# Will this change to a Trainium2 kernel pass its check?

The kernel runs 3 model parts in a row (pe, gru, lumina) on the 8 cores of one Trainium2 chip. It is written with Tile and Bass and kept as a source tree under src/, which a build step joins into one file. The check builds it, runs it in the instruction-level simulator with the race detector on, and compares the outputs with a reference. The source before the change passes.

## The change

~~~diff
--- a/src/common/banks.py
+++ b/src/common/banks.py
@@ -25,7 +25,6 @@
     ("turn_x", (5,), "gru_out", "l_in", ()),
     ("turn_n", (6, 0), "gru_out", "l_in", ("rows1_late",)),
     ("angles", (7,), "l_in", "l_in", ()),
-    ("warm_in", (2,), "l_in", "l_in", ()),
     ("pack", (0, 1, 2), "l_qkv", "l_qkv", ()),
     ("mean", (3, 4, 5), "l_qkv", "l_qkv", ()),
     ("l_v", (6, 7), "l_qkv", "l_qkv", ()),
@@ -37,7 +36,7 @@
     ("part", (0, 1, 2, 6), "l_wo", "l_wo", ()),
     ("sum", (7, 0), "l_wo", "l_wo", ("part",)),
     ("l_norm", (3, 4), "l_wo", "l_wo", ()),
-    ("rows1_early", (3, 4), "l_wo", "l_wo", ("l_norm",)),
+    ("rows1_early", (2, 3), "gru_out", "gru_out", ()),
     ("warm_wo2", (5,), "l_wo", "l_wo", ()),
     ("gate", (0, 2), "l_ff", "l_ff", ()),
     ("gated", (1, 6), "l_ff", "l_ff", ()),
--- a/src/gru/layer.py
+++ b/src/gru/layer.py
@@ -27,5 +27,5 @@
     steps.run(k, g, entry.spread, entry.last, between)
     tables.use(k, tables.ATTENTION)
     late = output.rows(k, g, 4, 2, banks.of("rows1_late")[0], [(k.dve, g.mul_n[5])], sb.g_y1[:, 1])
-    return g, late, lambda: output.rows(k, g, 0, 4, banks.of("rows1_early")[0], [(k.dve, k.dve.n), (k.act, k.act.n)], sb.g_y1[:, 0])
+    return g, late, lambda: output.rows(k, g, 0, 4, banks.of("rows1_early")[0], [(k.act, g.sig_z[5]), (k.act, g.sig_z[4])], sb.g_y1[:, 0])
 
--- a/src/lumina/layer.py
+++ b/src/lumina/layer.py
@@ -1,7 +1,4 @@
-from src.common import banks, tables
-from src.common.warm import warm
 from src.lumina import attention, enter, load, mlp, mod, output, project
-BANK_SPARE = banks.of("warm_in")
 def prefetch_early(k):
     for key, out, in_ in load.projection_weights(k):
         k.stream.push(key, out, in_, [(k.pe, k.up_done[7])])
@@ -14,11 +11,10 @@
         self.batch, self.mark = enter.load_angles(k), None
     def make(self, k):
         self.mark = enter.tables(k, self.batch)
-def heads(k, angles, ones):
-    warm(k, BANK_SPARE, 8)
-    h = enter.spread(k, mod.gains(k))
-    turns, v = project.run(k, h, angles, ones)
-    return output.partials(k, attention.run(k, turns, v))
+def project_heads(k, angles, ones):
+    return project.run(k, enter.spread(k, mod.gains(k)), angles, ones)
+def weigh_heads(k, turns, v):
+    output.partials(k, attention.run(k, turns, v))
 def middle(k, x):
     return output.finish(k, x)
 
--- a/src/lumina/plan.py
+++ b/src/lumina/plan.py
@@ -58,10 +58,12 @@
     ("l_y", V0 + 29696, (P, 12, 32), BF, "l_down", "end"),
     ("l_yn", V0 + 30464, (32, 1536), BF, "l_down", "end"),
 )
-MIDDLE_USE = (
-    "k_mats", "k_eps", "pe_y0", "g_w_o", "g_hC", "g_b_o", "g_y1", "l_mod", "l_g2", "l_recv", "l_x2", "l_xT", "l_x2b", "l_c", "l_sq2", "l_rstd",
-    "l_h2", "l_h2all",
+PROJECT_USE = (
+    "k_mats", "k_eps", "v_cols", "pe_y0", "pe_y0n", "g_w_o", "g_hC", "g_b_o", "g_y1", "l_angn", "l_angx", "l_cosT", "l_sinT", "l_mod", "l_g1",
+    "l_g2", "l_nall", "l_hT", "l_w_qkv", "l_sq", "l_ln", "l_rs", "l_qg", "l_t1", "l_t2", "l_qa", "l_ka", "l_va",
 )
+HEADS_USE = ("k_mats", "k_minus", "l_qa", "l_ka", "l_va", "l_m2", "l_PT", "l_lnr", "l_rl", "l_mix", "l_w_o", "l_send", "l_recv")
+MIDDLE_USE = ("k_mats", "k_eps", "l_mod", "l_g2", "l_recv", "l_x2", "l_xT", "l_x2b", "l_c", "l_sq2", "l_rstd", "l_h2", "l_h2all")
 TAIL_USE = (
     "k_mats", "l_mod", "l_recv", "l_x2", "l_h2all", "l_w_gate", "l_w_up", "l_w_down", "l_sg", "l_hid", "l_send", "l_c2", "l_y", "l_yn",
 )
--- a/src/pe/plan.py
+++ b/src/pe/plan.py
@@ -40,7 +40,7 @@
     ("pe_h2", A0 + 15360, (P, 8, 160), BF, "wo", "up"),
     ("pe_rstd", A0 + 17920, (P, 2, 160), F32, "wo", "wo"),
     ("pe_hid", A0 + 29184, (P, 32, 160), BF, "up", "down"),
-    ("pe_y0", A0 + 19200, (P, 8, 160), BF, "down", "l_wo"),
-    ("pe_y0n", A0 + 21760, (P, 2, 1024), BF, "down", "gru_out"),
+    ("pe_y0", A0 + 19200, (P, 8, 160), BF, "down", "l_in"),
+    ("pe_y0n", A0 + 21760, (P, 2, 1024), BF, "down", "l_qkv"),
 )
 
--- a/src/schedule.py
+++ b/src/schedule.py
@@ -1,7 +1,8 @@
 from concourse import mybir
-from src.common import tables
+from src.common import banks, tables
 from src.common.results import Rows
 from src.common.sections import passage, trunk
+from src.common.warm import warm
 from src.gru import layer as gru
 from src.lumina import enter, plan
 from src.lumina import layer as lumina
@@ -19,26 +20,28 @@
         angles = lumina.Angles(k)
         g, late, early = gru.run(k, entry, [lambda: None, lambda: lumina.prefetch_late(k)])
         x = enter.norm_and_send(k, g, late)
+    with passage(k, "project", plan.PROJECT_USE, (y0, y1)):
         ones = enter.blank(k)
         wide, narrow = mlp.rows(k, y)
+        first = early()[1]
         k.pe.after(k.dve, narrow)
         angles.make(k)
         k.x.arrived(k.pool, enter.NALL[1])
+        y1.send(k, 64, 32, sb.g_y1[0:32, 1], (k.act, late[1]))
+        y1.send(k, 0, 64, sb.g_y1[0:64, 0], (k.act, first))
         y0.send(k, 0, 128, sb.pe_y0n[:, 0], (k.act, wide))
         y0.send(k, 128, 32, sb.pe_y0n[0:32, 1], (k.dve, narrow))
-        lumina.heads(k, angles.mark, ones)
-        y0.arrived(k, k.sp)
-    with passage(k, "middle", plan.MIDDLE_USE, (y1,)):
+        turns, v = lumina.project_heads(k, angles.mark, ones)
+        for out in (y1, y0):
+            out.arrived(k, k.sp)
+    y1.store(k, k.outs[1], 6, 0)
+    y0.store(k, k.outs[0], 10, 0)
+    with passage(k, "heads", plan.HEADS_USE):
+        lumina.weigh_heads(k, turns, v)
+    with passage(k, "middle", plan.MIDDLE_USE):
         x2 = lumina.middle(k, x)
-        first = early()[1]
-        k.x.arrived(k.pool, "h2b")
-        y1.send(k, 64, 32, sb.g_y1[0:32, 1], (k.act, late[1]))
-        y1.send(k, 0, 64, sb.g_y1[0:64, 0], (k.act, first))
+        warm(k, banks.of("warm_wo2"), 12)
         tables.use(k, tables.SILU)
-        y1.arrived(k, k.sp)
-        k.x.arrived(k.sp, "h2b")
-    y0.store(k, k.outs[0], 10, 0)
-    y1.store(k, k.outs[1], 6, 0)
     with passage(k, "tail", plan.TAIL_USE, (y2,)):
         mlp_of_lumina.run(k, x2, lambda cols, ready: y2.send(k, 0, 32, sb.l_yn[:, cols], ready, cols=cols))
         k.x.departed(k.pool, k.x.sent)
~~~

## Review

The diff moves the bank row rows1_early from banks 3 and 4 in stage l_wo to banks 2 and 3 in stage gru_out, and drops warm_in. Which other rows of src/common/banks.py hold banks 2 and 3 in gru_out and l_in?

~~~text
$ cat -n src/common/banks.py | sed -n '1,75p'
1	from src.common.stages import STAGES
2	ROWS = (
3	    ("tile", (0, 1), "start", "qkv", ()),
4	    ("q", (2,), "start", "qkv", ()),
5	    ("k", (3,), "start", "qkv", ()),
6	    ("pair", (4, 5), "start", "qkv", ()),
7	    ("v", (6,), "start", "qkv", ()),
8	    ("spare", (7,), "start", "qkv", ()),
9	    ("max", (0, 1, 2, 3), "qkv", "att", ("tile", "q", "k")),
10	    ("score", (4, 5), "att", "att", ()),
11	    ("out", (6, 7), "att", "att", ()),
12	    ("own", (2, 3), "wo", "wo", ()),
13	    ("wo", (0, 1, 2, 3), "wo", "wo", ("own",)),
14	    ("norm", (4, 5), "wo", "wo", ()),
15	    ("mod", (7,), "wo", "up", ()),
16	    ("warm_wo", (6,), "wo", "wo", ()),
17	    ("up", (0, 1, 2, 3, 6, 7, 4, 5), "up", "up", ("mod",)),
18	    ("down", (0, 1, 2, 3), "down", "down", ()),
19	    ("rows0", (4, 7), "gru_out", "gru_out", ()),
20	    ("gate_a", (0, 1), "gru", "gru", ()),
21	    ("gate_b", (2, 3), "gru", "gru", ()),
22	    ("state", (5, 6), "down", "gru", ()),
23	    ("warm_gru", (7,), "gru", "gru", ()),
24	    ("rows1_late", (0, 1), "gru_out", "gru_out", ()),
25	    ("turn_x", (5,), "gru_out", "l_in", ()),
26	    ("turn_n", (6, 0), "gru_out", "l_in", ("rows1_late",)),
27	    ("angles", (7,), "l_in", "l_in", ()),
28	    ("warm_in", (2,), "l_in", "l_in", ()),
29	    ("pack", (0, 1, 2), "l_qkv", "l_qkv", ()),
30	    ("mean", (3, 4, 5), "l_qkv", "l_qkv", ()),
31	    ("l_v", (6, 7), "l_qkv", "l_qkv", ()),
32	    ("l_score", (0, 1, 2), "l_att", "l_att", ()),
33	    ("l_max", (3, 4, 5), "l_att", "l_att", ()),
34	    ("l_out", (3, 4, 5), "l_att", "l_att", ("l_max",)),
35	    ("l_row", (6, 7), "l_att", "l_att", ()),
36	    ("warm_att", (7,), "l_att", "l_att", ("l_row",)),
37	    ("part", (0, 1, 2, 6), "l_wo", "l_wo", ()),
38	    ("sum", (7, 0), "l_wo", "l_wo", ("part",)),
39	    ("l_norm", (3, 4), "l_wo", "l_wo", ()),
40	    ("rows1_early", (3, 4), "l_wo", "l_wo", ("l_norm",)),
41	    ("warm_wo2", (5,), "l_wo", "l_wo", ()),
42	    ("gate", (0, 2), "l_ff", "l_ff", ()),
43	    ("gated", (1, 6), "l_ff", "l_ff", ()),
44	    ("part2", (3, 4, 5, 7), "l_down", "l_down", ()),
45	    ("sum2", (0, 6), "l_down", "l_down", ()),
46	    ("rows2", (1, 2), "l_down", "l_down", ()),
47	)
48	def checked(rows):
49	    stage, table = STAGES.index, {}
50	    for i, (name, banks, first, last, _) in enumerate(rows):
51	        for other, others, a, b, _ in rows[:i]:
52	            meet = stage(first) <= stage(b) and stage(a) <= stage(last) and set(banks) & set(others)
53	            assert not meet or other in rows[i][4], (other, name)
54	        table[name] = banks
55	    return table
56	TABLE = checked(ROWS)
57	def of(name):
58	    banks = TABLE[name]
59	    return banks[0] if len(banks) == 1 else banks
~~~

In src/common/banks.py the table has no other row on banks 2 and 3 in gru_out, nor in l_in once warm_in goes; gate_b holds them in gru, pack and mean in l_qkv. The diff gives new waits to the closure that gru.run returns, and src/schedule.py calls it as early(). What does output.rows of src/gru, named in that hunk, wait for and read?

~~~text
$ cat -n src/gru/output.py | sed -n '1,60p'
1	from src.common.names import P
2	from src.gru.config import FIRST_BLOCK, KC, SEQ
3	def rows(k, g, first, steps, bank, free, out):
4	    nc, sb = k.nc, k.sb
5	    n, x0 = steps * SEQ, SEQ * (FIRST_BLOCK + first)
6	    ps = sb.bank(bank, 2)[0:n]
7	    for line, mark in free:
8	        k.pe.after(line, mark)
9	    k.pe.after(k.dve, g.compact[first + steps - 1])
10	    for i in range(8):
11	        k.stream.wait(k.pe, f"g_w_o{i}")
12	    marks = []
13	    for at, width in ((0, 512), (512, 256)):
14	        cols = slice(at, at + width)
15	        for c in range(KC):
16	            lhs = sb.g_hC[:, c, first : first + steps].rearrange("p s b -> p (s b)")
17	            nc.tensor.matmul(ps[:, cols], lhsT=lhs, rhs=sb.g_w_o[:, c, cols], start=(c == 0), stop=False)
18	        for c in range(at // P, (at + width) // P):
19	            nc.tensor.matmul(ps[:, c * P : (c + 1) * P], lhsT=sb.pe_y0[:, c, x0 : x0 + n], rhs=sb.k_ident[:, :], start=False, stop=False)
20	        inst = nc.tensor.matmul(ps[:, cols], lhsT=sb.k_ones[0:1, 0:n], rhs=sb.g_b_o[:, cols], start=False, stop=True)
21	        k.act.after(k.pe, k.pe.mark(inst))
22	        marks.append(k.act.mark(nc.scalar.copy(out[0:n, cols], ps[:, cols])))
23	    return marks
~~~

The same hunk of src/gru/layer.py replaces the waits on k.dve.n and k.act.n with g.sig_z[5] and g.sig_z[4]. Which function calls in the code around that hunk produce sig_z and mul_n?

~~~text
$ cat -n src/gru/layer.py | sed -n '1,35p'
1	from src.common import banks, tables
2	from src.common.lines import Batch
3	from src.gru import load, output, state, steps
4	from src.gru.config import KC
5	def prefetch(k):
6	    up = k.up_done
7	    for items, mark in ((load.input_weights(k), up[0]), (load.recurrent_weights(k), up[3]), (load.output_weights(k), up[5])):
8	        for key, out, in_ in items:
9	            k.stream.push(key, out, in_, [(k.pe, mark)])
10	def small_loads(k, free):
11	    batch = Batch(k.tc, "gru_small")
12	    for line, mark in free:
13	        k.pool.after(line, mark)
14	    load.small(k, batch)
15	    return batch
16	class Entry:
17	    def __init__(self, k, small):
18	        self.k, self.g, self.small, self.spread = k, steps.Steps(), small, None
19	    def chunk(self, c, mark):
20	        if c == 0:
21	            steps.first_state(self.k, self.g, self.small)
22	        if c < KC:
23	            self.spread = state.spread_input(self.k, c, mark)
24	        self.last = mark
25	def run(k, entry, between=()):
26	    sb, g = k.sb, entry.g
27	    steps.run(k, g, entry.spread, entry.last, between)
28	    tables.use(k, tables.ATTENTION)
29	    late = output.rows(k, g, 4, 2, banks.of("rows1_late")[0], [(k.dve, g.mul_n[5])], sb.g_y1[:, 1])
30	    return g, late, lambda: output.rows(k, g, 0, 4, banks.of("rows1_early")[0], [(k.dve, k.dve.n), (k.act, k.act.n)], sb.g_y1[:, 0])
~~~

output.rows writes two banks from bank 2 with the PE after the given marks and g.compact[3], reads g_hC, pe_y0, g_w_o and g_b_o, and copies on ACT; layer.py passes the Steps object g to steps.run. In src/gru/steps.py, which engine last reads gate_b, and which mark does sig_z[4] or sig_z[5] give?

~~~text
$ cat -n src/gru/steps.py | sed -n '1,80p'
1	from src.common import banks
2	from src.common.names import ACT, ALU
3	from src.common.warm import warm
4	from src.gru import state
5	from src.gru.config import EACH, GROUPS, KC, STEPS
6	BANKS_A, BANKS_B, BANK_SPARE = banks.of("gate_a"), banks.of("gate_b"), banks.of("warm_gru")
7	GATES = {"r": slice(0, 1), "z": slice(1, 2), "r n": slice(0, 3, 2), "z n": slice(1, 3)}
8	class Steps:
9	    def __init__(self):
10	        self.sig_z, self.mul_n, self.copied, self.turned, self.heads, self.tails = {}, {}, {}, {}, {}, {}
11	        self.new, self.compact = {}, {}
12	def products(k, lhs, w, gates, out, start, bias=None):
13	    nc, cols = k.nc, GATES[gates]
14	    n = EACH * len(range(3)[cols])
15	    for c in range(KC):
16	        by_gate = w[:, c].rearrange("p (g n) -> p g n", g=3)
17	        for j in range(GROUPS):
18	            rhs = by_gate[:, cols, EACH * j : EACH * (j + 1)]
19	            inst = nc.tensor.matmul(out[32 * j : 32 * j + 32, 0:n], lhsT=lhs[:, c], rhs=rhs, start=start and c == 0, stop=c == KC - 1, skip_group_check=True)
20	    if bias is not None:
21	        by_gate = bias.rearrange("p (g n) -> p g n", g=3)
22	        for j in range(GROUPS):
23	            rhs = by_gate[:, cols, EACH * j : EACH * (j + 1)]
24	            inst = nc.tensor.matmul(out[32 * j : 32 * j + 32, 0:n], lhsT=k.sb.k_ones[0:1, 0:32], rhs=rhs, start=False, stop=True, skip_group_check=True)
25	    return k.pe.mark(inst)
26	def input_r(k, g, s):
27	    sb = k.sb
28	    k.pe.after(k.dve, g.mul_n.get(s - 2))
29	    products(k, sb.g_xT[:, :, s], sb.g_w_in, "r", sb.bank(BANKS_A[s % 2]), True, sb.g_b_in[:, :])
30	def input_zn(k, g, s):
31	    sb = k.sb
32	    k.pe.after(k.act, g.sig_z.get(s - 2))
33	    return products(k, sb.g_xT[:, :, s], sb.g_w_in, "z n", sb.bank(BANKS_B[s % 2]), True, sb.g_b_in[:, :])
34	def keep_xn(k, g, s, mark):
35	    sb = k.sb
36	    k.act.after(k.pe, mark)
37	    k.act.after(k.dve, g.new.get(s - 2))
38	    g.copied[s] = k.act.mark(k.nc.scalar.copy(sb.g_xn[:, s % 2], sb.bank(BANKS_B[s % 2])[:, EACH : 2 * EACH]))
39	def state_part(k, g, s):
40	    sb, h = k.sb, k.sb.g_hT[:, :, s]
41	    k.pe.after(k.act, g.heads[s])
42	    k.pe.after(k.dve, g.tails[s])
43	    first = products(k, h, sb.g_w_back, "r n", sb.bank(BANKS_A[s % 2]), False)
44	    k.pe.after(k.act, g.copied[s])
45	    return first, products(k, h, sb.g_w_back, "z", sb.bank(BANKS_B[s % 2]), False)
46	def gates(k, g, s, marks):
47	    nc, sb = k.nc, k.sb
48	    a, b = sb.bank(BANKS_A[s % 2]), sb.bank(BANKS_B[s % 2])
49	    old = sb.g_h[:, s % 2]
50	    k.act.after(k.pe, marks[0])
51	    sig_r = k.act.mark(nc.scalar.activation(out=sb.g_r[:, :], in_=a[:, 0:EACH], func=ACT.Sigmoid))
52	    k.act.after(k.pe, marks[1])
53	    k.act.after(k.dve, g.new.get(s - 1))
54	    g.sig_z[s] = k.act.mark(nc.scalar.activation(out=sb.g_z[:, :], in_=b[:, 0:EACH], func=ACT.Sigmoid))
55	    k.dve.after(k.act, sig_r)
56	    g.mul_n[s] = k.dve.chain(nc.vector.tensor_mul(sb.g_t[:, :], sb.g_r[:, :], a[:, EACH : 2 * EACH]))
57	    k.act.after(k.dve, k.dve.mark(nc.vector.tensor_add(sb.g_t[:, :], sb.g_t[:, :], sb.g_xn[:, s % 2])))
58	    tanh = k.act.mark(nc.scalar.activation(out=sb.g_n[:, :], in_=sb.g_t[:, :], func=ACT.Tanh))
59	    k.dve.after(k.act, tanh)
60	    k.dve.chain(nc.vector.tensor_sub(sb.g_u[:, :], old, sb.g_n[:, :]))
61	    k.dve.after(k.act, g.sig_z[s])
62	    k.dve.chain(nc.vector.tensor_mul(sb.g_u[:, :], sb.g_u[:, :], sb.g_z[:, :]))
63	    k.dve.after(k.pe, g.turned[s])
64	    return k.dve.mark(nc.vector.tensor_add(sb.g_hb[:, :], sb.g_n[:, :], sb.g_u[:, :]))
65	def keep_state(k, g, s):
66	    sb = k.sb
67	    g.new[s] = k.dve.mark(k.nc.vector.tensor_add(sb.g_h[:, (s + 1) % 2], sb.g_n[:, :], sb.g_u[:, :]))
68	    k.act.after(k.dve, g.new[s])
69	    k.dve.after(k.dve, g.new[s])
70	def first_state(k, g, small):
71	    small.done(k.dve)
72	    small.done(k.pe)
73	    first = k.dve.mark(k.nc.vector.tensor_copy(k.sb.g_h[:, 0], k.sb.g_hb[:, :]))
74	    g.turned[0], g.heads[0], g.tails[0] = state.turn(k, 0, [])
75	    k.dve.after(k.dve, first)
76	def run(k, g, spread, y_last, between):
77	    for i in range(2):
78	        k.stream.wait(k.pe, f"g_w_in{i}")
79	    k.pe.after(k.dve, spread)
80	    k.pe.after(k.dve, y_last)
~~~

Readers of the gate_b banks in src/gru/steps.py are the ACT copy (line 38) and the ACT sigmoid (line 54), so the marks sig_z[4] and sig_z[5] of the two parities close that side. The rows then sit in banks 2 and 3, which pack and mean take. In src/lumina/project.py, which the hunk of lumina/layer.py calls, what do the first PE writes wait for?

~~~text
$ cat -n src/lumina/project.py | sed -n '1,75p'
1	from src.common import banks, norm, rope, vectors
2	from src.common.names import ACT, ALU, P
3	from src.lumina.config import KC, ORDER, TILES, TOKENS
4	BANKS, BANKS_MEAN, BANKS_V = banks.of("pack"), banks.of("mean"), banks.of("l_v")
5	LOADS = (("l_qkv0",), ("l_qkv1",), ("l_qkv2", "l_qkv3"))
6	def packs(sb):
7	    low, high = slice(0, 64), slice(64, 128)
8	    return (
9	        ("lumina_gq", [(low, sb.l_qa[0:64, 0]), (high, sb.l_qa[0:64, 1])]),
10	        ("lumina_gk", [(low, sb.l_ka[0:64, 0]), (high, sb.l_ka[0:64, 1])]),
11	        ("lumina_gqk", [(low, sb.l_qa[0:64, 2]), (high, sb.l_ka[0:64, 2])]),
12	    )
13	def product(k, i, h):
14	    nc, sb = k.nc, k.sb
15	    ps = sb.bank(BANKS[i])[:, 0:TOKENS]
16	    for key in LOADS[i]:
17	        k.stream.wait(k.pe, key)
18	    for j, c in enumerate(ORDER):
19	        k.pe.after(*h[j])
20	        inst = nc.tensor.matmul(ps, lhsT=sb.l_w_qkv[:, c, i * P : (i + 1) * P], rhs=sb.l_hT[:, c], start=(j == 0), stop=(j == KC - 1))
21	    raw = k.pe.mark(inst)
22	    k.act.after(k.pe, raw)
23	    return raw, k.act.mark(nc.scalar.activation(out=sb.l_sq[:, i], in_=ps, func=ACT.Square))
24	def head_norm(k, i, raw, square, gain):
25	    nc, sb = k.nc, k.sb
26	    ms = sb.bank(BANKS_MEAN[i])[:, 0:TOKENS]
27	    k.pe.after(k.act, square)
28	    mean = k.pe.mark(nc.tensor.matmul(ms, lhsT=sb.k_head[:, :], rhs=sb.l_sq[:, i], start=True, stop=True))
29	    m = norm.root(k, BANKS_MEAN[i], TOKENS, mean, 1, sb.k_eps[:, 1:2], sb.l_ln[:, i], sb.l_rs[:, i])
30	    k.dve.after(k.pe, raw)
31	    k.dve.after(k.act, m)
32	    return k.dve.mark(nc.vector.scalar_tensor_tensor(out=sb.l_qg[:, i], in0=sb.bank(BANKS[i])[:, 0:TOKENS], scalar=vectors.col(k, gain), in1=sb.l_rs[:, i], op0=ALU.mult, op1=ALU.mult))
33	def values(k, t, h):
34	    nc, sb = k.nc, k.sb
35	    ps = sb.bank(BANKS_V[t])[:, 0:192]
36	    k.stream.wait(k.pe, "l_qkv4")
37	    for c in range(KC):
38	        inst = nc.tensor.matmul(ps, lhsT=sb.l_hT[:, c, t * P : (t + 1) * P], rhs=sb.l_w_qkv[:, c, 384:576], start=(c == 0), stop=(c == KC - 1))
39	    k.act.after(k.pe, k.pe.mark(inst))
40	    for head in range(3):
41	        at = 64 * (head % 2)
42	        inst = nc.scalar.copy(sb.l_va[:, t, head, at : at + 64], ps[:, 64 * head : 64 * head + 64])
43	    return k.act.mark(inst)
44	def run(k, h, tables, ones):
45	    sb = k.sb
46	    raws, squares, turns = {}, {}, {}
47	    plan = packs(sb)
48	    k.pe.after(k.act, tables)
49	    raws[0], squares[0] = product(k, 0, h)
50	    raws[1], squares[1] = product(k, 1, h)
51	    normed = {0: head_norm(k, 0, raws[0], squares[0], plan[0][0])}
52	    raws[2], squares[2] = product(k, 2, h)
53	    normed[1] = head_norm(k, 1, raws[1], squares[1], plan[1][0])
54	    k.act.after(k.dve, ones)
55	    values(k, 0, h)
56	    normed[2] = head_norm(k, 2, raws[2], squares[2], plan[2][0])
57	    for i in range(3):
58	        if i == 1:
59	            v = values(k, 1, h)
60	        k.dve.after(k.act, tables)
61	        turns[i] = rope.rotate(k, sb.l_qg[:, i], (k.dve, normed[i]), TOKENS, sb.l_cosT[:, :], sb.l_sinT[:, :], BANKS[i], (k.dve, normed[i]), sb.l_t1[:, i], sb.l_t2[:, i], plan[i][1])
62	    return turns, v
~~~

In project.py line 48 the PE waits for the ACT mark called tables, then products write banks 0 to 2 and head_norm the mean banks; whether that mark comes after the copy of early() is open. The diff adds passages with plan.PROJECT_USE and plan.HEADS_USE and shortens pe_y0. In src/lumina/plan.py, which tiles and stages does the table place?

~~~text
$ cat -n src/lumina/plan.py | sed -n '1,72p'
1	from src.common.names import BF, F32, P
2	from src.pe.plan import A0
3	W0 = 68608
4	V0 = 4096
5	L0, L1 = A0, A0 + 29184 + 18048
6	ROWS = (
7	    ("l_w_qkv", W0, (P, 12, 576), BF, "down", "l_qkv"),
8	    ("l_w_o", W0 + 13824, (P, 2, 1536), BF, "down", "l_wo"),
9	    ("l_w_mod0", A0 + 29184, (P, 12, 640), BF, "wo", "wo"),
10	    ("l_w_mod3", A0 + 44544, (P, 12, 128), BF, "wo", "wo"),
11	    ("l_w_mod1", 4096, (P, 12, 256), BF, "att", "wo"),
12	    ("l_w_mod2", A0 + 20736, (P, 12, 128), BF, "wo", "wo"),
13	    ("l_w_gate", W0 + 47616, (P, 12, 512), BF, "gru", "l_ff"),
14	    ("l_w_up", W0 + 59904, (P, 12, 512), BF, "gru", "l_ff"),
15	    ("l_w_down", W0 + 72192, (P, 4, 1536), BF, "gru", "l_down"),
16	    ("l_silu", 3264, (P, 12), BF, "start", "wo"),
17	    ("l_modown", 3296, (P, 9), F32, "start", "gru"),
18	    ("l_mod", 3360, (P, 8, 9), F32, "start", "end"),
19	    ("l_g1", 3648, (P, 12), F32, "start", "end"),
20	    ("l_g2", 3712, (P, 12), F32, "start", "end"),
21	    ("l_th", 3776, (P, 12), F32, "start", "gru"),
22	    ("l_c0", 3872, (P, 12), F32, "start", "gru"),
23	    ("l_n", L0, (P, 768), BF, "l_in", "l_in"),
24	    ("l_nT", L0 + 1536, (P, 6, 32), BF, "l_in", "l_in"),
25	    ("l_nall", L0 + 7680, (P, 8, 6, 32), BF, "up", "l_in"),
26	    ("l_xT", L1, (P, 6, 32), BF, "l_in", "l_wo"),
27	    ("l_angx", W0 + 84480, (P, 8, 2, 32, 2), BF, "gru", "l_in"),
28	    ("l_angn", W0 + 86528, (P, 2, 2, 32), BF, "gru", "l_in"),
29	    ("l_cosT", W0 + 86784, (P, 256), BF, "gru", "l_qkv"),
30	    ("l_sinT", W0 + 87296, (P, 256), BF, "gru", "l_qkv"),
31	    ("l_recv", V0, (P, 8, 384), BF, "l_in", "l_down"),
32	    ("l_h2all", V0 + 6144, (P, 8, 12, 32), BF, "l_in", "l_ff"),
33	    ("l_hT", V0 + 12288, (P, 12, 256), BF, "l_in", "l_qkv"),
34	    ("l_sq", V0 + 18432, (P, 3, 256), BF, "l_qkv", "l_qkv"),
35	    ("l_rs", V0 + 19968, (P, 3, 256), F32, "l_qkv", "l_qkv"),
36	    ("l_ln", V0 + 23040, (P, 3, 256), F32, "l_qkv", "l_qkv"),
37	    ("l_qg", V0 + 26112, (P, 3, 256), BF, "l_qkv", "l_qkv"),
38	    ("l_t1", V0 + 27648, (P, 3, 256), BF, "l_qkv", "l_qkv"),
39	    ("l_t2", V0 + 29184, (P, 3, 256), BF, "l_qkv", "l_qkv"),
40	    ("l_qa", V0 + 30720, (P, 3, 256), BF, "l_in", "l_att"),
41	    ("l_ka", V0 + 32256, (P, 3, 256), BF, "l_in", "l_att"),
42	    ("l_va", V0 + 33792, (P, 2, 3, 128), BF, "l_in", "l_att"),
43	    ("l_PT", V0 + 35328, (P, 3, 2, 256), BF, "l_att", "l_att"),
44	    ("l_lnr", V0 + 38400, (P, 2, 256), F32, "l_att", "l_att"),
45	    ("l_rl", V0 + 40448, (P, 2, 256), F32, "l_att", "l_att"),
46	    ("l_m2", V0 + 42496, (P, 6), BF, "l_att", "l_att"),
47	    ("l_mix", V0 + 42528, (P, 2, 256), BF, "l_att", "l_wo"),
48	    ("l_send", V0 + 43552, (P, 8, 12, 32), BF, "l_wo", "l_down"),
49	    ("l_x2", V0 + 18432, (P, 12, 32), F32, "l_wo", "l_down"),
50	    ("l_x2b", V0 + 19968, (P, 12, 32), BF, "l_wo", "l_wo"),
51	    ("l_c", V0 + 20736, (P, 12, 32), F32, "l_wo", "l_wo"),
52	    ("l_sq2", V0 + 22272, (P, 12, 32), BF, "l_wo", "l_wo"),
53	    ("l_rstd", V0 + 23040, (P, 2, 32), F32, "l_wo", "l_wo"),
54	    ("l_h2", V0 + 23296, (P, 12, 32), BF, "l_wo", "l_wo"),
55	    ("l_hid", V0 + 24064, (P, 4, 256), BF, "l_ff", "l_down"),
56	    ("l_sg", V0 + 26112, (P, 2, 256), F32, "l_ff", "l_ff"),
57	    ("l_c2", V0 + 28160, (P, 12, 32), F32, "l_down", "l_down"),
58	    ("l_y", V0 + 29696, (P, 12, 32), BF, "l_down", "end"),
59	    ("l_yn", V0 + 30464, (32, 1536), BF, "l_down", "end"),
60	)
61	MIDDLE_USE = (
62	    "k_mats", "k_eps", "pe_y0", "g_w_o", "g_hC", "g_b_o", "g_y1", "l_mod", "l_g2", "l_recv", "l_x2", "l_xT", "l_x2b", "l_c", "l_sq2", "l_rstd",
63	    "l_h2", "l_h2all",
64	)
65	TAIL_USE = (
66	    "k_mats", "l_mod", "l_recv", "l_x2", "l_h2all", "l_w_gate", "l_w_up", "l_w_down", "l_sg", "l_hid", "l_send", "l_c2", "l_y", "l_yn",
67	)
~~~

The diff ends pe_y0 in l_in, extends pe_y0n to l_qkv, moves the y1 sends and the wait for their arrival with the same arguments, and calls passage with new ones. What do the definitions of the Rows methods in src/common/results.py say about waits and queues?

~~~text
$ grep -rnE '^.*$' src/common/results.py
1:from src.common.names import BF, CORES
2:RUN = 2048
3:class Rows:
4:    def __init__(self, k, name, rows, width):
5:        self.name, self.pieces = name, []
6:        self.buf = k.nc.dram_tensor(f"rows_{name}", [CORES, rows, width], BF)
7:        self.got = k.tc.alloc_semaphore(f"got_{name}")
8:    def send(self, k, at, n, src, *ready, cols=slice(None)):
9:        key = f"{self.name}_{at}_{cols.start or 0}"
10:        for line, mark in ready:
11:            k.pool.after(line, mark)
12:        k.x.send(key, self.buf[:, at : at + n, cols], src, repeat="R p f -> S R p f")
13:        self.pieces.append(key)
14:    def arrived(self, k, line):
15:        for key in self.pieces:
16:            k.x.arrived(line, key)
17:        line.e.clobber_nop([line.e.lower_ap(self.buf[:, :, :])])
18:        line.e.nop().then_inc(self.got, 1)
19:    def store(self, k, out, blocks, first):
20:        n = CORES * 16
21:        dst = out[first * n : (first + blocks) * n, :].rearrange("(i c b) d -> i c (b d)", c=CORES, b=16)
22:        src = self.buf[:, 16 * first : 16 * (first + blocks), :].rearrange("c (i b) d -> i c (b d)", b=16)
23:        for i in range(blocks):
24:            k.nc.sync.dma_start(out=dst[i], in_=src[i], cond=k.pid < 1, max_dma_last_dim=RUN)
~~~

The schedule hunk of the diff opens passage(k, name, use, results) from src/common/sections.py four times in place of twice, tail included. How does passage end, and which tiles does it hold?

~~~text
$ cat -n src/common/sections.py | sed -n '1,70p'
1	from contextlib import contextmanager
2	def trunk(k, name):
3	    return k.tc.tile_critical(name=name)
4	@contextmanager
5	def passage(k, name, uses, rows=()):
6	    fin = k.tc.alloc_semaphore(f"fin_{name}")
7	    lines = (k.pe, k.act, k.dve, k.pool)
8	    done = {(fin, len(lines)): k.sb.whole(uses)}
9	    done |= {(r.got, 1): [r.buf[:, :, :]] for r in rows}
10	    with k.tc.tile_critical(name=name, done=done):
11	        yield
12	        for line in lines:
13	            line.after(line, line.n)
14	            line.e.nop().then_inc(fin, 1)
~~~

The three results showed pe_y0 in MIDDLE_USE, per-piece keys given to k.x.send, and a passage at whose end each of four engines waits for its own last mark and adds 1 to fin, with whole(uses) listed in done under fin and 4; the base A0 is not yet known. Where is A0 set, which rows place the tiles named in the diff, and where are k.x.send and arrived defined?

~~~text
$ grep -rnE 'A0 =|A0 \+ (1[6-9]|2[0-9])|^    \("g_|def (send|arrived|departed|tables|whole)\b|STAGES =' src
src/pe/plan.py:2:W_QKV, W_O, W_UP, W_DN, A0 = 4096, 10240, 26624, 92160, 157696
src/pe/plan.py:14:    ("pe_qb", A0 + 24576, (P, 2, 512), BF, "start", "qkv"),
src/pe/plan.py:15:    ("pe_t1", A0 + 26624, (P, 2, 512), BF, "start", "qkv"),
src/pe/plan.py:17:    ("pe_cvb", A0 + 28672, (P, P), F32, "start", "qkv"),
src/pe/plan.py:18:    ("pe_qa", A0 + 29184, (P, 2, 1280), BF, "start", "att"),
src/pe/plan.py:29:    ("pe_m2", A0 + 20480, (P, 2, 4, 2), F32, "att", "att"),
src/pe/plan.py:30:    ("pe_m1", A0 + 20608, (P, 2, 4), BF, "att", "att"),
src/pe/plan.py:31:    ("pe_ln", A0 + 20672, (P, 512), F32, "att", "att"),
src/pe/plan.py:32:    ("pe_rl", A0 + 22720, (P, 512), F32, "att", "att"),
src/pe/plan.py:33:    ("pe_mix", A0 + 24768, (P, 8, 160), BF, "att", "wo"),
src/pe/plan.py:41:    ("pe_rstd", A0 + 17920, (P, 2, 160), F32, "wo", "wo"),
src/pe/plan.py:42:    ("pe_hid", A0 + 29184, (P, 32, 160), BF, "up", "down"),
src/pe/plan.py:43:    ("pe_y0", A0 + 19200, (P, 8, 160), BF, "down", "l_wo"),
src/pe/plan.py:44:    ("pe_y0n", A0 + 21760, (P, 2, 1024), BF, "down", "gru_out"),
src/gru/plan.py:4:G0 = A0 + 29184 + 10240
src/gru/plan.py:6:    ("g_w_in", W0, (P, 6, 2304), BF, "down", "gru"),
src/gru/plan.py:7:    ("g_w_back", W0 + 27648, (P, 6, 2304), BF, "down", "gru"),
src/gru/plan.py:8:    ("g_w_o", W0 + 55296, (P, 6, 768), BF, "down", "l_wo"),
src/gru/plan.py:9:    ("g_h", G0, (P, 2, 192), F32, "down", "gru"),
src/gru/plan.py:10:    ("g_hb", G0 + 1536, (P, 192), BF, "down", "gru"),
src/gru/plan.py:11:    ("g_hT", G0 + 1920, (P, 6, 7, 32), BF, "down", "gru_out"),
src/gru/plan.py:12:    ("g_xT", G0 + 4608, (P, 6, 6, 32), BF, "down", "gru_out"),
src/gru/plan.py:13:    ("g_b_in", G0 + 6912, (1, 2304), BF, "down", "gru"),
src/gru/plan.py:14:    ("g_b_o", G0 + 11520, (1, 768), BF, "down", "l_wo"),
src/gru/plan.py:15:    ("g_r", A0 + 25856, (P, 192), F32, "gru", "gru"),
src/gru/plan.py:16:    ("g_z", A0 + 26624, (P, 192), F32, "gru", "gru"),
src/gru/plan.py:17:    ("g_xn", A0 + 34688, (P, 2, 192), F32, "gru", "gru"),
src/gru/plan.py:18:    ("g_u", A0 + 28160, (P, 192), F32, "gru", "gru"),
src/gru/plan.py:19:    ("g_t", A0 + 28928, (P, 192), F32, "gru", "gru"),
src/gru/plan.py:20:    ("g_n", A0 + 29696, (P, 192), F32, "gru", "gru"),
src/gru/plan.py:21:    ("g_hC", A0 + 33536, (P, 6, 6, 16), BF, "gru", "l_wo"),
src/gru/plan.py:22:    ("g_y1", A0 + 30464, (P, 2, 768), BF, "gru", "l_wo"),
src/common/stages.py:1:STAGES = ("start", "qkv", "att", "wo", "up", "down", "gru", "gru_out", "l_in", "l_qkv", "l_att", "l_wo", "l_ff", "l_down", "end")
src/common/arena.py:28:    def whole(self, names):
src/common/results.py:8:    def send(self, k, at, n, src, *ready, cols=slice(None)):
src/common/results.py:14:    def arrived(self, k, line):
src/common/consts.py:11:def tables():
src/common/exchange.py:6:    def send(self, key, dst, src, behind=None, **pattern):
src/common/exchange.py:18:    def arrived(self, line, key):
src/common/exchange.py:23:    def departed(self, line, sent):
(46 lines in all)
~~~

The listing, cut at 40 of 46 lines, sets A0 to 157696 in src/pe/plan.py and places pe_y0n at A0+21760, ending with 4096 bytes at A0+25856, where g_r begins; no listed l_ row lies there in l_qkv. It also pointed to exchange.py for send, arrived and departed. How does exchange.py count arrivals and which engine queue does send use?

~~~text
$ cat -n src/common/exchange.py | sed -n '1,50p'
1	class Exchange:
2	    def __init__(self, tc, nc):
3	        self.tc, self.nc = tc, nc
4	        self.left, self.sent = tc.alloc_semaphore("exchange_left"), 0
5	        self.came = {}
6	    def send(self, key, dst, src, behind=None, **pattern):
7	        if behind:
8	            self.arrived(*behind)
9	        sem = self.tc.alloc_semaphore(f"came_{key}")
10	        self.nc.gpsimd.remote_dma_broadcast_einops(dst, src, sem, self.left, **pattern)
11	        self.sent += self.nc.gpsimd.remote_dma_broadcast_local_sem_inc
12	        self.came[key] = (sem, 16)
13	        return self.sent
14	    def gather(self, key, dst, src, behind=None):
15	        return self.send(key, dst, src, behind, repeat="R p f -> S p R f")
16	    def scatter(self, key, dst, src, behind=None):
17	        return self.send(key, dst, src, behind, rearrange="R p S f -> S p R f")
18	    def arrived(self, line, key):
19	        sem, value = self.came[key]
20	        if line.seen.get(key, 0) < value:
21	            line.e.wait_ge(sem, value)
22	            line.seen[key] = value
23	    def departed(self, line, sent):
24	        if line.seen.get("left", 0) < sent:
25	            line.e.wait_ge(self.left, sent)
26	            line.seen["left"] = sent
~~~

exchange.py allots one semaphore per key with value 16 and each send goes on the Pool engine, so the arrival counts of y0, y1 and lumina pieces cannot meet; for departures all sends share exchange_left. The diff drops both k.x.arrived waits on h2b, and project.py waits for the tables mark. In src/lumina, who else waits for h2b?

~~~text
$ grep -rnE 'arrived\(|departed\(|gather\(|scatter\(|h2b|warm\(|def (tables|gains|spread|partials|finish|run|blank|norm_and_send)|return k\.|k\.act\.mark.*(cosT|sinT)|k_(ones|eps|minus|head)' src/lumina
src/lumina/reduce.py:5:def spread(k, m, ps, mark):
src/lumina/reduce.py:9:    k.x.departed(line, k.send_free)
src/lumina/reduce.py:17:    k.x.scatter(f"{key}{half}", dst, k.sb.l_send[:, :, chunks].rearrange("p s m t -> p s (m t)"), (k.pool, behind))
src/lumina/reduce.py:21:    k.x.arrived(k.pe, f"{key}{half}")
src/lumina/reduce.py:29:    return k.dve.chain(k.nc.vector.tensor_mul(out, sums, gate))
src/lumina/output.py:7:def partials(k, mixed):
src/lumina/output.py:24:def finish(k, x_mark):
src/lumina/output.py:26:    warm(k, BANK_SPARE, 5)
src/lumina/output.py:34:    def gather(half, mark):
src/lumina/output.py:37:        k.x.gather(f"h2{'ab'[half]}", sb.l_h2all[:, :, chunks].rearrange("p r c t -> p r (c t)"), sb.l_h2[:, chunks].rearrange("p c t -> p (c t)"), (k.pool, "att1"))
src/lumina/output.py:40:        sb.k_eps[:, 1:2], BANKS_NORM, sb.l_h2[:, :, :], sb.l_g2[:, :], mod.vector(k, SHIFT_M, 0, KC), lambda i: warm(k, BANK_SPARE, (4, 8)[i]), gather,
src/lumina/layer.py:18:    warm(k, BANK_SPARE, 8)
src/lumina/mlp.py:15:            k.x.arrived(k.pe, ("h2a", "h2b")[c // 6])
src/lumina/mlp.py:27:def run(k, x2_mark, follow):
src/lumina/mlp.py:42:            reduce.send(k, "ff", spreads, "h2b")
src/lumina/project.py:28:    mean = k.pe.mark(nc.tensor.matmul(ms, lhsT=sb.k_head[:, :], rhs=sb.l_sq[:, i], start=True, stop=True))
src/lumina/project.py:29:    m = norm.root(k, BANKS_MEAN[i], TOKENS, mean, 1, sb.k_eps[:, 1:2], sb.l_ln[:, i], sb.l_rs[:, i])
src/lumina/project.py:32:    return k.dve.mark(nc.vector.scalar_tensor_tensor(out=sb.l_qg[:, i], in0=sb.bank(BANKS[i])[:, 0:TOKENS], scalar=vectors.col(k, gain), in1=sb.l_rs[:, i], op0=ALU.mult, op1=ALU.mult))
src/lumina/project.py:43:    return k.act.mark(inst)
src/lumina/project.py:44:def run(k, h, tables, ones):
src/lumina/plan.py:62:    "k_mats", "k_eps", "pe_y0", "g_w_o", "g_hC", "g_b_o", "g_y1", "l_mod", "l_g2", "l_recv", "l_x2", "l_xT", "l_x2b", "l_c", "l_sq2", "l_rstd",
src/lumina/mod.py:7:    return k.sb.l_mod[:, :, :].rearrange("p r j -> p (r j)")[:, at : at + count]
src/lumina/mod.py:16:    return k.pool.mark(nc.gpsimd.tensor_scalar_mul(sb.l_silu[:, :], sb.l_c0[:, :], 0.5))
src/lumina/mod.py:30:    return k.pe.mark(inst)
src/lumina/mod.py:37:    k.x.gather("mod", sb.l_mod[:, :, :], sb.l_modown[:, :])
src/lumina/mod.py:39:def gains(k):
src/lumina/mod.py:41:    k.x.arrived(k.dve, "mod")
src/lumina/mod.py:43:    return k.dve.mark(nc.vector.tensor_scalar_add(sb.l_g2[:, :], vector(k, GAIN_M, 0, KC), 1.0))
src/lumina/enter.py:17:def norm_and_send(k, g, rows_marks):
src/lumina/enter.py:42:        k.x.gather(NALL[i], sb.l_nall[:, :, chunks].rearrange("p r c t -> p r (c t)"), sb.l_nT[:, chunks].rearrange("p c t -> p (c t)"), (k.pool, "mod"))
src/lumina/enter.py:49:def tables(k, batch):
src/lumina/enter.py:55:def blank(k):
src/lumina/enter.py:59:    return k.dve.mark(nc.vector.memset(sb.l_va[:, :, :, :], 1.0))
src/lumina/enter.py:60:def spread(k, gains):
src/lumina/enter.py:67:        k.x.arrived(line, NALL[i // XC])
src/lumina/attention.py:6:def run(k, turns, v):
src/lumina/attention.py:29:        warm(k, BANK_SPARE, 1)
src/lumina/attention.py:32:    warm(k, BANK_SPARE, 8)
src/lumina/load.py:2:    return k.ins[name][:, :].rearrange("(k p) n -> p k n", p=128)
~~~

The grep showed mlp.py line 15 making the PE wait for h2b, with line 42 sending ff behind it; it did not show what ACT instruction gives tables. reduce.py line 9 waits on departed with k.send_free, a count that moved sends can reach. Where is send_free set, and which lines write l_cosT and l_sinT?

~~~text
$ grep -rnE 'send_free|x\.sent|departed\(|l_cosT|l_sinT|def tables|(passage|trunk)\(k|heads\(k|line = |k\.l_send|sb\.l_send|reduce\.(spread|send)|partials\(' src
src/main.py:19:        self.up_done, self.send_free = {}, 0
src/pe/layer.py:60:        k.x.departed(line, k.x.sent)
src/schedule.py:17:    with trunk(k, "trunk"):
src/schedule.py:29:        lumina.heads(k, angles.mark, ones)
src/schedule.py:31:    with passage(k, "middle", plan.MIDDLE_USE, (y1,)):
src/schedule.py:42:    with passage(k, "tail", plan.TAIL_USE, (y2,)):
src/schedule.py:44:        k.x.departed(k.pool, k.x.sent)
src/common/sections.py:2:def trunk(k, name):
src/common/sections.py:5:def passage(k, name, uses, rows=()):
src/common/consts.py:11:def tables():
src/common/exchange.py:23:    def departed(self, line, sent):
src/build.py:75:        module, there, line = self.names[name]
src/build.py:111:            line = self.text.split("\n")[n.lineno - 1].encode()
src/lumina/reduce.py:6:    dst, src = k.sb.l_send[:, :, m], ps.rearrange("p (s t) -> p s t", t=OWN)
src/lumina/reduce.py:9:    k.x.departed(line, k.send_free)
src/lumina/reduce.py:17:    k.x.scatter(f"{key}{half}", dst, k.sb.l_send[:, :, chunks].rearrange("p s m t -> p s (m t)"), (k.pool, behind))
src/lumina/output.py:7:def partials(k, mixed):
src/lumina/output.py:21:        spreads.append(reduce.spread(k, m, ps, mark))
src/lumina/output.py:23:            reduce.send(k, "att", spreads, "nallb")
src/lumina/layer.py:17:def heads(k, angles, ones):
src/lumina/layer.py:21:    return output.partials(k, attention.run(k, turns, v))
src/lumina/mlp.py:29:    k.send_free = k.x.sent
src/lumina/mlp.py:40:        spreads.append(reduce.spread(k, m, ps, k.pe.mark(inst)))
src/lumina/mlp.py:42:            reduce.send(k, "ff", spreads, "h2b")
src/lumina/project.py:61:        turns[i] = rope.rotate(k, sb.l_qg[:, i], (k.dve, normed[i]), TOKENS, sb.l_cosT[:, :], sb.l_sinT[:, :], BANKS[i], (k.dve, normed[i]), sb.l_t1[:, i], sb.l_t2[:, i], plan[i][1])
src/lumina/plan.py:29:    ("l_cosT", W0 + 86784, (P, 256), BF, "gru", "l_qkv"),
src/lumina/plan.py:30:    ("l_sinT", W0 + 87296, (P, 256), BF, "gru", "l_qkv"),
src/lumina/enter.py:49:def tables(k, batch):
src/lumina/enter.py:53:    angles.add(k, [(sb.l_angn[:, i], out[:, :].rearrange("p (c s b) -> p s c b", s=2, b=16)) for i, out in enumerate((sb.l_cosT, sb.l_sinT))])
src/lumina/enter.py:66:        line = (k.dve, k.act, k.dve)[i % 3]
~~~

The grep showed send_free set to k.x.sent at mlp.py line 29, after the y0 and y1 sends in both orders, so its total is unchanged. It showed angles.add at enter.py line 53 for l_cosT and l_sinT, not the ACT instruction behind the mark. Does the check confirm that the changed kernel passes?

## Verdict

1. The change computes the early rows before the Lumina projection, in banks 2 and 3, sends and stores y1 sooner, and splits passages.
2. Before, rows1_early waited on k.dve.n and k.act.n. Now it waits on sig_z[5] and sig_z[4]. Both gate_b readers in steps.py are on ACT (lines 38 and 54); line 44 puts the copy ahead of the z products that line 52 makes sig_z await. Closed.
3. The weightiest risk is bank 2 or 3 being overwritten before the ACT copy (output.py line 22). project.py line 48 makes the PE wait for an ACT mark from angles.make, issued after early(). Head_norm writes bank 3 after a later ACT square (line 27). The instruction making that mark was not read, so this is likely closed.
4. pe_y0 is now last read before angles.make. pe_y0n ends at A0+21760+4096 = A0+25856, where g_r begins; no listed Lumina row overlaps it in l_qkv. Closed as far as listed.
5. Each send has its own arrival semaphore (exchange.py line 9). The send_free total is unchanged. mlp.py line 15 still waits for h2b. Closed.
6. SP waits for y1 and y0 only after their sends are issued; no cycle was seen.
7. Open: completeness of PROJECT_USE and HEADS_USE, and the warm call after middle, were not fully traced. They are weighed as likely sound.

Forecast: passes.

## The check

~~~text
tile_stack_pe_gru_lumina.py: 46 modules, 1838 lines
Relative error of output 0 in the simulator: 2.944e-03
Relative error of output 1 in the simulator: 3.911e-03
Relative error of output 2 in the simulator: 4.373e-03
1 passed
~~~

## What the pass rests on

The check confirms that the kernel passes, with errors of 2.944e-03, 3.911e-03 and 4.373e-03. Of the moved y1 sends on Pool, that of g_y1[0:32, 1] waits for the ACT mark late[1] and that of g_y1[0:64, 0] for the ACT mark first. Does enter.tables or norm_and_send, which run around early(), give Pool another wait on ACT, and what is the tables mark?

~~~text
$ cat -n src/lumina/enter.py | sed -n '15,75p'
15	    copy = k.nc.scalar.copy if copier is k.act else k.nc.vector.tensor_copy
16	    return copier.mark(copy(out.rearrange("p c t -> p (c t)"), ps))
17	def norm_and_send(k, g, rows_marks):
18	    nc, sb = k.nc, k.sb
19	    y = sb.g_y1[0:32, 1]
20	    rows_mark = rows_marks[1]
21	    for i, cols in enumerate((slice(0, 512), slice(512, 768))):
22	        k.dve.after(k.act, rows_marks[i])
23	        inst = nc.vector.bn_stats(sb.v_st[0:32, 0, i], y[:, cols])
24	    k.dve.chain(inst)
25	    stats = k.dve.mark(nc.vector.bn_aggr(sb.v_mv[0:32, 0], sb.v_st[0:32, 0].rearrange("p a b -> p (a b)")))
26	    rs = sb.v_rs[0:32, 0:1]
27	    k.pool.after(k.dve, stats)
28	    k.pool.chain(nc.gpsimd.tensor_scalar_add(rs, sb.v_mv[0:32, 0, 1:2], EPS))
29	    root = k.pool.mark(consts.inverse_root(k, rs, 1, 32))
30	    k.dve.after(k.pool, root)
31	    k.dve.after(k.dve, stats)
32	    marks, parts = [], ((slice(0, 384), slice(0, 3)), (slice(384, 768), slice(3, 6)))
33	    for cols, _ in parts:
34	        n, x = sb.l_n[0:32, cols], y[:, cols]
35	        marks.append(k.dve.mark(nc.vector.tensor_scalar(out=n, in0=x, scalar1=sb.v_mv[0:32, 0, 0:1], scalar2=rs, op0=ALU.subtract, op1=ALU.mult)))
36	    k.pe.after(k.act, g.heads[6])
37	    k.pe.after(k.dve, g.tails[6])
38	    x = turn(k, y, (k.act, rows_mark), BANK_X, sb.l_xT[:, :, :], k.act)
39	    for i, (cols, chunks) in enumerate(parts):
40	        copier = (k.act, k.dve)[i]
41	        k.pool.after(copier, turn(k, sb.l_n[0:32, cols], (k.dve, marks[i]), BANKS_N[i], sb.l_nT[:, chunks], copier))
42	        k.x.gather(NALL[i], sb.l_nall[:, :, chunks].rearrange("p r c t -> p r (c t)"), sb.l_nT[:, chunks].rearrange("p c t -> p (c t)"), (k.pool, "mod"))
43	    return x
44	def load_angles(k):
45	    batch = Batch(k.tc, "l_angles")
46	    k.pool.after(k.pe, k.down_done)
47	    load.angles(k, batch)
48	    return batch
49	def tables(k, batch):
50	    sb = k.sb
51	    batch.done(k.pool)
52	    angles = rope.Tables(sb.l_angx, BANK_ANGLES)
53	    angles.add(k, [(sb.l_angn[:, i], out[:, :].rearrange("p (c s b) -> p s c b", s=2, b=16)) for i, out in enumerate((sb.l_cosT, sb.l_sinT))])
54	    return angles.copied
55	def blank(k):
56	    nc, sb = k.nc, k.sb
57	    nc.vector.memset(sb.l_qa[64:128, :, :], 0.0)
58	    nc.vector.memset(sb.l_ka[64:128, :, :], 1.0)
59	    return k.dve.mark(nc.vector.memset(sb.l_va[:, :, :, :], 1.0))
60	def spread(k, gains):
61	    sb, marks = k.sb, []
62	    k.act.after(k.dve, gains)
63	    k.dve.after(k.dve, gains)
64	    for i, c in enumerate(ORDER):
65	        dst = sb.l_hT[:, c].rearrange("p (r t) -> p r t", t=32)
66	        line = (k.dve, k.act, k.dve)[i % 3]
67	        k.x.arrived(line, NALL[i // XC])
68	        marks.append((line, norm.affine(k, line, dst, sb.l_nall[:, :, c % XC], sb.l_g1[:, c : c + 1], mod.vector(k, SHIFT_A, c))))
69	    return marks
~~~

enter.py shows the Pool waiting on ACT in norm_and_send (line 41), in program order before early(), and batch.done on Pool; the tables mark is angles.copied of rope.Tables, whose engine is not shown here. Which engine waits do the Tables methods hold, in particular any of Pool on ACT?

~~~text
$ grep -rnE 'class |def |after\(|copied|mark\(|gpsimd|chain\(' src/common/rope.py
2:class Tables:
3:    def __init__(self, wide, bank):
4:        self.wide, self.bank, self.turned, self.copied = wide, bank, 0, 0
5:    def add(self, k, jobs):
7:        k.pool.after(k.pe, self.turned)
12:                spread = k.pool.mark(nc.gpsimd.tensor_copy(self.wide[:, 4 * i : 4 * i + n, h], src))
13:        k.pe.after(k.pool, spread)
14:        k.pe.after(k.act, self.copied)
20:        self.turned = k.pe.mark(inst)
21:        k.act.after(k.pe, self.turned)
24:            self.copied = k.act.mark(nc.scalar.copy(out, cols.rearrange("p (t c b) -> p t c b", c=8, b=16)))
25:class Turn:
27:def rotate(k, raw, raw_mark, n, cos, sin, bank, bank_free, t1, t2, outs):
30:    k.pe.after(*raw_mark)
31:    k.pe.after(*bank_free)
32:    r.turned = k.pe.mark(nc.tensor.matmul(ps, lhsT=sb.k_turn[:, :], rhs=raw, start=True, stop=True))
33:    k.dve.after(*raw_mark)
35:    k.dve.after(k.pe, r.turned)
36:    r.sin = k.dve.chain(nc.vector.tensor_mul(t2, ps, sin))
39:    r.done = k.dve.mark(inst)
~~~

rope.py shows tables made by ACT copies (line 24), closing the bank 2 and 3 hazard; the Pool there waits on the PE with the initial turned count of 0 (line 7), and rope.py printed no Pool wait on ACT. Does the run fail when the Pool send of g_y1's early rows loses its wait on first?

The wait of Pool on the ACT mark first guards the send of g_y1[0:64, 0], which the ACT copies in src/gru/output.py line 22 fill. Between the early rows and that send the change has angles.make, the NALL arrival and the send of the late rows with its wait on late[1]; neither that arrival nor late[1] asks for these copies. Without the wait the send should read g_y1 while ACT may still write it, likely a race between ACT and the Pool's broadcast; the wait on wide for y0 comes later and is older than the copies too.

~~~diff
--- a/src/schedule.py
+++ b/src/schedule.py
@@ -28,7 +28,7 @@
         angles.make(k)
         k.x.arrived(k.pool, enter.NALL[1])
         y1.send(k, 64, 32, sb.g_y1[0:32, 1], (k.act, late[1]))
-        y1.send(k, 0, 64, sb.g_y1[0:64, 0], (k.act, first))
+        y1.send(k, 0, 64, sb.g_y1[0:64, 0])
         y0.send(k, 0, 128, sb.pe_y0n[:, 0], (k.act, wide))
         y0.send(k, 128, 32, sb.pe_y0n[0:32, 1], (k.dve, narrow))
         turns, v = lumina.project_heads(k, angles.mark, ones)
~~~

The build likely succeeds and the simulator likely stops with a RaceCondition on g_y1 between an ACT copy and the Pool broadcast.

~~~text
tile_stack_pe_gru_lumina.py: 46 modules, 1838 lines
E   concourse.bass_interp.WorkerRaceCondition: Worker process crashed during simulation: 1 (exit code 1), 2 (exit code 1), 3 (exit code 1), 4 (exit code 1), 5 (exit code 1), 6 (exit code 1), 7 (exit code 1)
E   Worker 2 raised bass_rust.RaceCondition: Single-core race (core 1)
E   READ(timed_kernel/g_y1_171) without proper synchronization with prior op WRITE(timed_kernel/g_y1_171) which is Activation instruction #182, but this READ is only synchronized with Activation instructions through #180.
E   Prior Instruction I-3471 : ACT TensorCopy wait:S[line_pe]>=286 out=[dt.bfloat16@timed_kernel/g_y1_171_set:[[1536, 64], [1, 512]]] in=[dt.float32@psum_banks_set+1024:[[4096, 64], [1, 512]]]  update:S[line_act]++1 layer=timed_kernel
E   Current Instruction I-3499 :  PL RemoteDMABroadcastHostgenTriggerAnt out=[dt.bfloat16@rows_y1_set:[[1, 1], [1, 565248]]] in=[dt.bfloat16@timed_kernel/g_y1_171_set:[[1536, 64], [1, 768]]] contiguous_bytes=1536 remote_sem=142 remote_sem_name=came_y1_0_0 local_sem_update=SyncUpdate(sync_type='semaphore', id=112, ant_name='exchange_left', update_mode='sem-add-imm', update_value=16, update_reg=None) src_stride_d=0 src_stride_i=262144 src_stride_j=0 dst_stride_s=147456 dst_stride_i=1536 dst_stride_j=0 dim_i=64 dim_j=1 dst_shared=False cce=0 cce_dtype=0 replica_group_size=8 port_peer_only=False  layer=timed_kernel
E   Prior WRITE AP: PhysicalAccessPattern(ap=[[1536, 64], [1, 512]], offset=0, dtype=dt.bfloat16, dynamic_ap_info=None, memref='timed_kernel/g_y1_171', memsetref='timed_kernel/g_y1_171_set', shape_register=None, bass_ap=None)
E   Current READ AP: PhysicalAccessPattern(ap=[[1536, 64], [1, 768]], offset=0, dtype=dt.bfloat16, dynamic_ap_info=None, memref='timed_kernel/g_y1_171', memsetref='timed_kernel/g_y1_171_set', shape_register=None, bass_ap=None)
E   Shadow view of prior WRITE:2008
E   Shadow view of current READ:2050
E   Prior Instruction Traceback:
E     File "test_sim_stack_pe_gru_lumina.py", line 1161, in test_tile_stack_pe_gru_lumina
E       _rtest()
E     File "test_sim_stack_pe_gru_lumina.py", line 867, in test_tile_stack_pe_gru_lumina
E       _ret = tile_stack_pe_gru_lumina_kernel(tc, ins, outs)
E     File "src/main.py:35, in tile_stack_pe_gru_lumina_kernel
E       schedule__run(k)
E     File "src/schedule.py:14, in schedule__run
E       schedule__stages(k)
E     File "src/schedule.py:26, in schedule__stages
E       first = early()[1]
E     File "src/gru/layer.py:30, in <lambda>
E       return g, late, lambda: gru_output__rows(k, g, 0, 4, common_banks__of("rows1_early")[0], [(k.act, g.sig_z[5]), (k.act, g.sig_z[4])], sb.g_y1[:, 0])
E     File "src/gru/output.py:22, in gru_output__rows
E       marks.append(k.act.mark(nc.scalar.copy(out[0:n, cols], ps[:, cols])))
E   Current Instruction Traceback:
E     File "test_sim_stack_pe_gru_lumina.py", line 1161, in test_tile_stack_pe_gru_lumina
E       _rtest()
E     File "test_sim_stack_pe_gru_lumina.py", line 867, in test_tile_stack_pe_gru_lumina
E       _ret = tile_stack_pe_gru_lumina_kernel(tc, ins, outs)
E     File "src/main.py:35, in tile_stack_pe_gru_lumina_kernel
E       schedule__run(k)
E     File "src/schedule.py:14, in schedule__run
E       schedule__stages(k)
E     File "src/schedule.py:31, in schedule__stages
E       y1.send(k, 0, 64, sb.g_y1[0:64, 0])
E     File "src/common/results.py:12, in send
E       k.x.send(key, self.buf[:, at : at + n, cols], src, repeat="R p f -> S R p f")
E     File "src/common/exchange.py:10, in send
E       self.nc.gpsimd.remote_dma_broadcast_einops(dst, src, sem, self.left, **pattern)
E     File "concourse/bass.py", line 830, in remote_dma_broadcast_einops
E   caused by RuntimeError: in instruction I-3499: OpDebugInfo(OpDebugInfoData { op_name: None, tensorizer_id: None, filename: Some("tile_stack_pe_gru_lumina.py"), lineno: Some(58), bass_funcname: Some("common_exchange__Exchange.send"), kernel_name: Some("test_tile_stack_pe_gru_lumina:timed_kernel"), 
E   (The other workers' errors are in this exception's `raised`, and on stderr.)
1 failed
~~~

## Why

In src/schedule.py the changed kernel calls early() before angles.make, and on Pool the send of g_y1[0:64, 0] waits for first, the ACT mark of the second copy of the early rows (src/gru/output.py line 22). Deleting this wait alone gave a RaceCondition: the Pool broadcast read g_y1, written by Activation instruction #182, while synchronized only through #180. For banks 2 and 3, the early rows wait for sig_z[4] and sig_z[5], and src/lumina/project.py line 48 makes the PE wait for the ACT copies of src/common/rope.py line 24, issued after the early rows. No run removed these bank waits, so the runs do not isolate them. In these runs the send of the early rows of g_y1 held with its wait on first and raced without it.

Read before the verdict: src/common/banks.py:1-75, src/gru/output.py:1-60, src/gru/layer.py:1-35, src/gru/steps.py:1-80, src/lumina/project.py:1-75, src/lumina/plan.py:1-72, src/common/sections.py:1-70, src/common/exchange.py:1-50.
